# Will this change to a Trainium2 kernel pass its check?

The kernel runs 4 model parts in a row (aimv2, gmlpb, mamba370, rnnt) on the 8 cores of one Trainium2 chip. It is written with Tile and Bass and kept as a source tree under src/, which a build step joins into one file. The check builds it, runs it in the instruction-level simulator with the race detector on, and compares the outputs with a reference. The source before the change passes.

## The change

~~~diff
--- a/src/aimv2/attention.py
+++ b/src/aimv2/attention.py
@@ -59,7 +59,7 @@
                 qkv_weight(k, WEIGHTS[i], w[WEIGHTS[i]])
         k.stream.issue("wo0")
         k.core = nc.sync.partition_id()
-        k.stream.issue("up2")
+        k.stream.issue("up1")
         k.pool.hold(nc.tensor, ready)
         k.pool.hold(nc.scalar, ready)
         k.pool.hold(nc.vector, ready)
@@ -83,41 +83,38 @@
                     at = [int(n) for n in name[len(kind):].split("_")]
                     (attend.turned if kind == "T" and len(at) == 2 else steps[kind])(*at)
         pid = nc.gpsimd.partition_id()
+        run(FRONT)
+        permuted = permute(k)
         rows = vectors.load(k, vector_lane, pid)
-        run(FRONT)
+        filled = k.pool.n
         s.need(nc.gpsimd, "SQ7")
         k.pool.hold(nc.gpsimd)
         consts.rest(k)
         k.pool.hold(nc.gpsimd)
-        permute(k, range(4, 8))
-        permuted = k.pool.n
         s.need(nc.gpsimd, "SC9")
         own = own_rows(k, own_lane, pid)
         run(frames())
         turn, banks = Turn(k), [k.bank[b] for b in range(5) if b != attend.bank["P8"]]
         s.need(nc.tensor, "X9_2", "C9_0")
-        k.pool.hold(nc.tensor, permuted)
         vector_lane.hold(nc.tensor, rows)
+        k.pool.hold(nc.tensor, filled)
         spread = vectors.spread_out(k, k.bank[5], vectors.spread(k, k.bank[5]))
-        turn.tiles(banks, 4)
+        turned = turn.tiles(banks, 0)
         k.pe.hold(nc.sync)
-        k.stream.issue("gate3")
-        s.need(nc.gpsimd, "V9", "q2")
-        permute(k, range(4))
-        left = k.pool.n
-        vector_lane.hold(nc.gpsimd, rows)
-        turned = [turn.copy(nc.vector, k.dve) for _ in range(4)]
+        k.stream.issue("gate2")
+        turned = turn.tiles(banks, 4)
         k.act.hold(nc.tensor, spread)
         s.need(nc.tensor, "PD1", "PD2", "CN2")
         columns = vectors.turn(k, k.bank[5:7])
         warm(k, k.bank[7], 5)
-        finished(k, ["wp0", "wp1", "prow"], (k.pool, left), (vector_lane, rows))
-        finished(k, "wposT", turned[-1])
+        finished(k, ["wp0", "wp1"], (k.pool, permuted))
+        finished(k, "prow", (vector_lane, rows))
+        finished(k, "wposT", *turned)
         finished(k, "send1a", s.at["PD1"])
         finished(k, "send1b", s.at["PD2"])
         finished(k, ["rows", "cols", "urows", "ucols"], (vector_lane, rows), (k.dve, columns))
         finished(k, ["brows", "blhs", "spread", "h0"], (vector_lane, rows), (k.act, spread))
         finished(k, ["xo_0", "xo_1"], (own_lane, own))
-        finished(k, [f"bank{b}" for b in range(8)], (k.pe, k.pe.n), turned[-1], (k.dve, columns), (k.act, spread))
+        finished(k, [f"bank{b}" for b in range(8)], (k.pe, k.pe.n), *turned, (k.dve, columns), (k.act, spread))
         behind(k)
 
--- a/src/aimv2/dense.py
+++ b/src/aimv2/dense.py
@@ -7,14 +7,13 @@
 from src.common.section import behind as ending, finished, section
 from src.gmlpb import dense_in, offset
 from src.gmlpb.loads import constants
-from src.gmlpb.position import Turn
 from src.mamba370 import weights
-EARLY = 3
+EARLY = 4
 ISSUE = {1: "down01", 2: "win1", 4: "win2", 5: "down10"}
 def dense(k):
     nc = k.nc
     with section(k, "aimv2_dense"):
-        own, turn = Own(k), Turn(k)
+        own = Own(k)
         sums = Steps(k)
         for h in (1, 0):
             for c in range(4):
@@ -31,7 +30,6 @@
         k.stream.issue("wpg")
         ready = [own.last_turn(k.bank[6])]
         own.root()
-        turn.tiles(k.bank[4:6], 0)
         for lane, c in ready:
             lane.hold(nc.tensor, c)
         gate_up.ahead(k, 0, (k.bank[0], k.bank[1]))
@@ -39,8 +37,6 @@
         gate_up.ahead(k, 1, (k.bank[2], k.bank[3]))
         k.stream.take(nc.vector)
         nc.scalar.preload_act_table_set(SILU)
-        for _ in range(2):
-            copied = turn.copy(nc.scalar, k.act)
         def behind(g):
             if g in ISSUE:
                 k.stream.issue(ISSUE[g])
@@ -51,7 +47,6 @@
         ready = gate_up.gate_up(k, ready, behind)
         nc.scalar.preload_act_table_set(LN_EXP)
         k.act(nc.scalar.activation(k["hf"][:], k["spread"][:, vectors.A_LOG], ACT.Exp))
-        copied[0].hold(nc.tensor, copied[1])
         k.dve.hold(nc.tensor, ready[-2])
         weights.tap_diagonals(k)
         pieces = [(k.bank[6], slice(0, 384)), (k.bank[4], slice(384, 512))]
@@ -81,19 +76,14 @@
         for lane, c in added:
             lane.hold(nc.tensor, c)
         counts = dense_in.first_half(k, banks)
-        k.act.hold(nc.tensor, done[1])
-        turn.tiles(seconds[0:2], 2)
         pairs = (k.bank[6], k.bank[4]), seconds[0:2]
         sums = gate_up.later(k, 0, pairs[0])
         k.pe.hold(nc.sync, sums[1])
         k.stream.issue("wout1")
         gelued = list(dense_in.gelu_first(k, counts, banks))
-        for _ in range(2):
-            turned = turn.copy(nc.vector, k.dve)
-        turned[0].hold(nc.tensor, turned[1])
+        k.act.hold(nc.tensor, done[1])
         gate_up.later(k, 1, pairs[1], 0, EARLY)
         end = gate_up.later_out(k, 0, pairs[0], sums)
-        finished(k, "wposT", turned)
         for b, c in zip((0, 3, 1, 2), [done[2], *gelued]):
             finished(k, f"bank{b}", (k.act, c))
         finished(k, ["bank4", "bank6", "hid"], (k.dve, end))
--- a/src/gmlpb/plan.py
+++ b/src/gmlpb/plan.py
@@ -1,8 +1,8 @@
-from src.common.arena import CONST, EXTRA, RECV
+from src.common.arena import CONST, EXTRA, RECV, RING, SLOT
 from src.common.arena import WORK as W
 from src.common.dims import ABC, BF16, CORES, F32
 from src.gmlpb.config import DIM, HALF, OURS, RUN, RUNS, T, TILES
-WPP = [W + 12352, W + 13888, W + 16640, W + 18176, *(EXTRA + 1536 * i for i in range(4))]
+WPP = [*(RING + 13 * SLOT + 1536 * i for i in range(4)), *(EXTRA + 1536 * i for i in range(4))]
 PLAN = {
     **{f"wpp{i}": (WPP[i], [ABC, RUNS, CORES * RUN], BF16) for i in range(8)},
     "y1": (W + 15552, [ABC, DIM], BF16),
--- a/src/gmlpb/position.py
+++ b/src/gmlpb/position.py
@@ -1,8 +1,8 @@
 from src.common.dims import ABC, BF16
 from src.gmlpb.config import RUN, RUNS
-def permute(k, tiles):
+def permute(k):
     g, copy = k.nc.gpsimd, k.nc.gpsimd.tensor_copy
-    for t in tiles:
+    for t in range(8):
         name = f"wp{t // 4}"
         k.stream.ready(g, name)
         src, out = k[name][:, t % 4, :], k[f"wpp{t}"][:].rearrange("p q (c t) -> p q c t", t=RUN)
@@ -10,21 +10,22 @@
         copy(out[:, :, :, 0:10], src[:, 0:480].rearrange("p (i c j) -> p j c i", i=10, c=8))
         copy(out[:, 0:4, :, 10], src[:, 480:512].rearrange("p (c r) -> p r c", c=8))
         copy(out[:, 4:6, :, 10], last[:, :, 0:2].rearrange("p c r -> p r c"))
-        k.pool(copy(out[:, :, :, 11:16], last[:, :, 2:32].rearrange("p c (t q) -> p q c t", q=RUNS)))
+        c = k.pool(copy(out[:, :, :, 11:16], last[:, :, 2:32].rearrange("p c (t q) -> p q c t", q=RUNS)))
+    return c
 class Turn:
     def __init__(self, k):
-        self.k, self.open = k, []
+        self.k, self.at = k, []
     def tiles(self, banks, first):
-        k = self.k
-        for t, bank in enumerate(banks, first):
+        k, nc = self.k, self.k.nc
+        for i, bank in enumerate(banks):
+            t = first + i
+            if len(self.at) >= len(banks):
+                lane, c = self.at[-len(banks)]
+                lane.hold(nc.tensor, c)
             ps = bank[:].bitcast(BF16)[:, 0:RUNS * ABC].rearrange("p (q t) -> p q t", q=RUNS)
             for q in range(RUNS):
-                last = k.nc.tensor.transpose(ps[:, q], k[f"wpp{t}"][:, q, :], k["ident"][0:ABC, 0:ABC])
-            self.open.append((t, ps, k.pe(last)))
-    def copy(self, engine, lane):
-        k = self.k
-        t, ps, count = self.open.pop(0)
-        k.pe.hold(engine, count)
-        copy = engine.copy if engine is k.nc.scalar else engine.tensor_copy
-        return lane, lane(copy(k["wposT"][:, :, ABC * t:ABC * t + ABC], ps))
+                last = nc.tensor.transpose(ps[:, q], k[f"wpp{t}"][:, q, :], k["ident"][0:ABC, 0:ABC])
+            k.pe.hold(nc.vector, k.pe(last))
+            self.at.append((k.dve, k.dve(nc.vector.tensor_copy(k["wposT"][:, :, ABC * t:ABC * t + ABC], ps))))
+        return self.at[-1:]
 
~~~

## Review

The change moves wpp0 to wpp3 into the ring area from slot 13 on, moves all permutes to the front and turns all eight tiles in attention. This read of src/aimv2/attention.py asks what order the gpsimd, tensor and stream work has there today.

~~~text
$ cat -n src/aimv2/attention.py | sed -n '1,80p'
1	from src.aimv2.attend import Attend
2	from src.aimv2.config import TILES
3	from src.aimv2.loads import gain, own_rows, qkv_weight, x_tile
4	from src.aimv2.norm import Norm
5	from src.aimv2.qkv import Heads
6	from src.common import consts, vectors
7	from src.common.dims import LN_EXP
8	from src.common.lanes import Steps
9	from src.common.pe import warm
10	from src.common.section import behind, finished, section
11	from src.gmlpb.position import Turn, permute
12	WEIGHTS = {1: "k", 2: "q", 3: "v"}
13	FRONT = ("SQ0", "SQ1", "RT0", "SC0", "RT1", "T0", "SC1", "T1", "D0", "SQ2", "Wk", "D1", "RT2", "SC2", "k0a", "SQ3", "T2", "Wq", "RT3", "Ek0a",
14	         "D2", "q0a", "SC3", "SQ5", "T3", "Eq0a", "SQ4", "D3", "RT4", "SQ6", "SC4", "k0b", "SC5", "Ek0b", "T4", "SQ7", "q0b", "SQ8", "D4", "T5",
15	         "Eq0b", "RT6", "SC6", "D5", "SC7", "T6", "V0", "D6", "SQ9", "T7", "V1", "RT8", "D7", "SC8", "V2", "SC9", "T8", "D8", "V3", "T9", "k1", "D9",
16	         "Ek1", "EV0", "M0_0", "R0_0", "k2", "Ek2", "M0_1", "R0_1", "M0_2", "R0_2", "G0", "M1_0", "R1_0", "M1_1", "R1_1")
17	BEHIND = {0: ("V4", "V5"), 1: ("V6", "V7", "V8", "V9"), 2: ("q1",), 5: ("q2",), 6: ("CP0",), 10: ("CP1",)}
18	ACT_FIRST = {7: ("CN0",)}
19	ACT_AMONG = {2: ("EV1", "EV2"), 3: ("Eq1",), 6: ("Eq2",)}
20	DVE_EARLY = {7: ("PD0",)}
21	DVE_LAST = {5: ("CL0",), 9: ("CL1",)}
22	def frames():
23	    out = []
24	    for f in range(TILES + 1):
25	        here, before, last = f < TILES, f >= 1, f >= 2
26	        out += ACT_FIRST.get(f, ())
27	        if here and f > 1:
28	            out += [f"{step}{f}_{j}" for j in range(2) for step in "MR"]
29	        out += DVE_EARLY.get(f, ())
30	        if before:
31	            out += [f"X{f - 1}_0", *ACT_AMONG.get(f, ())]
32	        if last:
33	            out += [f"T{f - 2}_0", f"C{f - 2}_0", f"T{f - 2}_1"]
34	        if before:
35	            out += [f"X{f - 1}_1", f"X{f - 1}_2"]
36	        if last:
37	            out.append(f"C{f - 2}_1")
38	        if here and f:
39	            out += [f"M{f}_2", f"R{f}_2", f"G{f}"]
40	        out += DVE_LAST.get(f, ())
41	        if f >= 3:
42	            out.append(f"P{f - 3}")
43	        out += BEHIND.get(f, ())
44	    return out + ["CN1", "CL2", "T9_0", "C9_0", "T9_1", "C9_1", "PD1", "P8", "CP2", "CN2", "P9", "PD2"]
45	def attention(k):
46	    nc = k.nc
47	    with section(k, "aimv2_attention"):
48	        s = Steps(k)
49	        norm, attend = Norm(k, s), Attend(k, s, range(5))
50	        heads = Heads(k, s)
51	        nc.scalar.preload_act_table_set(LN_EXP)
52	        ready = consts.first(k)
53	        ga, w, own_lane, vector_lane = k.io[TILES], dict(zip("kqv", k.io[TILES + 1:TILES + 4])), k.io[TILES + 4], k.io[TILES + 5]
54	        for i in range(TILES):
55	            x_tile(k, i)
56	            if i == 0:
57	                gain(k, ga)
58	            if i in WEIGHTS:
59	                qkv_weight(k, WEIGHTS[i], w[WEIGHTS[i]])
60	        k.stream.issue("wo0")
61	        k.core = nc.sync.partition_id()
62	        k.stream.issue("up2")
63	        k.pool.hold(nc.tensor, ready)
64	        k.pool.hold(nc.scalar, ready)
65	        k.pool.hold(nc.vector, ready)
66	        warm(k, k.bank[7], 8)
67	        ga.hold(nc.gpsimd)
68	        s.mark("ga", k.pool, nc.gpsimd.tensor_copy(k["ga"][:], k["garows"][:]))
69	        heads.scale("v", w["v"], nc.gpsimd, k.pool)
70	        steps = {"SQ": norm.square, "RT": norm.root, "SC": norm.scale, "D": norm.drain, "V": heads.values, "EV": heads.values_out,
71	                 "M": attend.scores, "R": attend.reduce, "G": attend.gather, "X": attend.weights, "T": norm.turn, "C": attend.copy, "P": attend.product,
72	                 "CL": attend.close, "CP": attend.spread, "CN": attend.spread_out, "PD": attend.place}
73	        def run(names):
74	            for name in names:
75	                if name in ("Wk", "Wq"):
76	                    heads.scale(name[1], w[name[1]], nc.vector, k.dve)
77	                elif name[0] in "kq":
78	                    heads.project(name)
79	                elif name[0:2] in ("Ek", "Eq"):
80	                    heads.project_out(name[1:])
~~~

The printed lines put the copy of garows into ga and heads.scale of v on gpsimd ahead of FRONT, partition_id on sync, and wo0 and up2 on the stream. This read asks how attention.py ends and what the section's finishing lines are.

~~~text
$ cat -n src/aimv2/attention.py | sed -n '80,125p'
80	                    heads.project_out(name[1:])
81	                else:
82	                    kind = name.rstrip("0123456789_")
83	                    at = [int(n) for n in name[len(kind):].split("_")]
84	                    (attend.turned if kind == "T" and len(at) == 2 else steps[kind])(*at)
85	        pid = nc.gpsimd.partition_id()
86	        rows = vectors.load(k, vector_lane, pid)
87	        run(FRONT)
88	        s.need(nc.gpsimd, "SQ7")
89	        k.pool.hold(nc.gpsimd)
90	        consts.rest(k)
91	        k.pool.hold(nc.gpsimd)
92	        permute(k, range(4, 8))
93	        permuted = k.pool.n
94	        s.need(nc.gpsimd, "SC9")
95	        own = own_rows(k, own_lane, pid)
96	        run(frames())
97	        turn, banks = Turn(k), [k.bank[b] for b in range(5) if b != attend.bank["P8"]]
98	        s.need(nc.tensor, "X9_2", "C9_0")
99	        k.pool.hold(nc.tensor, permuted)
100	        vector_lane.hold(nc.tensor, rows)
101	        spread = vectors.spread_out(k, k.bank[5], vectors.spread(k, k.bank[5]))
102	        turn.tiles(banks, 4)
103	        k.pe.hold(nc.sync)
104	        k.stream.issue("gate3")
105	        s.need(nc.gpsimd, "V9", "q2")
106	        permute(k, range(4))
107	        left = k.pool.n
108	        vector_lane.hold(nc.gpsimd, rows)
109	        turned = [turn.copy(nc.vector, k.dve) for _ in range(4)]
110	        k.act.hold(nc.tensor, spread)
111	        s.need(nc.tensor, "PD1", "PD2", "CN2")
112	        columns = vectors.turn(k, k.bank[5:7])
113	        warm(k, k.bank[7], 5)
114	        finished(k, ["wp0", "wp1", "prow"], (k.pool, left), (vector_lane, rows))
115	        finished(k, "wposT", turned[-1])
116	        finished(k, "send1a", s.at["PD1"])
117	        finished(k, "send1b", s.at["PD2"])
118	        finished(k, ["rows", "cols", "urows", "ucols"], (vector_lane, rows), (k.dve, columns))
119	        finished(k, ["brows", "blhs", "spread", "h0"], (vector_lane, rows), (k.act, spread))
120	        finished(k, ["xo_0", "xo_1"], (own_lane, own))
121	        finished(k, [f"bank{b}" for b in range(8)], (k.pe, k.pe.n), turned[-1], (k.dve, columns), (k.act, spread))
122	        behind(k)
~~~

This search asks where RING, SLOT, EXTRA and wpp occur in the whole of src, so that the owners of the new bytes can be found.

~~~text
$ grep -rnE 'RING|SLOT|EXTRA|wpp' src
src/main.py:25:    k.stream = Stream(k, schedule.LOADS, schedule.SLOT)
src/aimv2/plan.py:2:from src.common.arena import CONST, EXTRA, RECV
src/aimv2/plan.py:24:    "send1b": (EXTRA + 6144, [128, 8, D], BF16),
src/schedule.py:16:SLOT = [*range(14), 1,
src/common/arena.py:8:RING = 86 * KB
src/common/arena.py:9:SLOT = 8 * KB
src/common/arena.py:10:SLOTS = 14
src/common/arena.py:11:EXTRA = RING + SLOT * SLOTS
src/common/stream.py:1:from src.common.arena import RING, SLOT, SLOTS
src/common/stream.py:7:        self.lane = [Lane(k.tc, f"slot{s}") for s in range(SLOTS + 1)]
src/common/stream.py:24:        return self.k.place(name, RING + SLOT * s, shape)
src/gmlpb/plan.py:1:from src.common.arena import CONST, EXTRA, RECV
src/gmlpb/plan.py:5:WPP = [W + 12352, W + 13888, W + 16640, W + 18176, *(EXTRA + 1536 * i for i in range(4))]
src/gmlpb/plan.py:7:    **{f"wpp{i}": (WPP[i], [ABC, RUNS, CORES * RUN], BF16) for i in range(8)},
src/gmlpb/position.py:8:        src, out = k[name][:, t % 4, :], k[f"wpp{t}"][:].rearrange("p q (c t) -> p q c t", t=RUN)
src/gmlpb/position.py:22:                last = k.nc.tensor.transpose(ps[:, q], k[f"wpp{t}"][:, q, :], k["ident"][0:ABC, 0:ABC])
src/mamba370/plan.py:1:from src.common.arena import CONST, EXTRA, RECV
src/mamba370/plan.py:35:    "send5_0": (EXTRA + 6144, [128, CORES, AB], BF16),
src/mamba370/plan.py:36:    "send5_1": (EXTRA + 7168, [128, CORES, AB], BF16),
~~~

The search showed RING at 86 KB, slots of 8 KB and EXTRA after 14 of them, so wpp0 to wpp3 move into slot 13. This read asks how the stream places, issues, waits for and releases slots.

~~~text
$ cat -n src/common/stream.py | sed -n '1,80p'
1	from src.common.arena import RING, SLOT, SLOTS
2	from src.common.lanes import Lane
3	from src.common.section import finished
4	class Stream:
5	    def __init__(self, k, loads, slots):
6	        self.k, self.loads, self.next = k, loads, 0
7	        self.lane = [Lane(k.tc, f"slot{s}") for s in range(SLOTS + 1)]
8	        self.slot = {load[0]: s for load, s in zip(loads, slots, strict=True)}
9	        self.holder, self.freed = {}, set()
10	        self.credit, self.arrival = {}, {}
11	        k.lanes += self.lane
12	        k.loose |= set(self.lane)
13	    def restart(self):
14	        self.credit, self.arrival = {}, {}
15	    def take(self, engine):
16	        name, shape, _ = self.loads[self.next]
17	        s = self.slot[name]
18	        old = self.holder.get(s)
19	        assert old is None or old in self.freed, f"{name} would overwrite {old}, which is still in use"
20	        for lane, count in self.credit.pop(s, ()):
21	            lane.hold(engine, count)
22	        self.holder[s] = name
23	        self.next += 1
24	        return self.k.place(name, RING + SLOT * s, shape)
25	    def issue(self, upto):
26	        k = self.k
27	        while upto not in self.holder.values() or self.holder[self.slot[upto]] != upto:
28	            name, _, parts = self.loads[self.next]
29	            t, lane = self.take(k.nc.sync), self.lane[self.slot[name]]
30	            for where, src in parts(k):
31	                lane.dma(k.nc.sync.dma_start(out=t[where], in_=src))
32	            self.arrival[name] = lane.n
33	            finished(k, name, (lane, lane.n))
34	    def ready(self, engine, *names):
35	        for name in names:
36	            if name in self.arrival:
37	                self.lane[self.slot[name]].hold(engine, self.arrival[name])
38	    def release(self, name, lane, count, last=True, also=()):
39	        s = self.slot[name]
40	        arrived = [(self.lane[s], self.arrival[name])] if name in self.arrival else []
41	        finished(self.k, name, *arrived, (lane, count), *also)
42	        if last:
43	            self.credit[s] = ((lane, count), *also)
44	            self.freed.add(name)
~~~

The search showed that slots come from schedule.SLOT. This read of src/schedule.py asks which load uses slot 13 and when.

~~~text
$ cat -n src/schedule.py | sed -n '1,60p'
1	from src.aimv2 import loads as aimv2_loads
2	from src.aimv2.attention import attention
3	from src.aimv2.dense import dense
4	from src.common import exchange, outputs
5	from src.gmlpb import loads as gmlpb_loads
6	from src.gmlpb.config import RUN
7	from src.gmlpb.dense_out import dense_out
8	from src.gmlpb.spatial import spatial
9	from src.mamba370 import loads as mamba_loads
10	from src.mamba370.sequence import sequence
11	from src.rnnt.last import last
12	from src.rnnt import loads as rnnt_loads
13	LOADS = [*gmlpb_loads.POSITION, *aimv2_loads.FIRST, *mamba_loads.W_IN, *aimv2_loads.DOWN[0],
14	         *gmlpb_loads.W_IN, gmlpb_loads.W_OUT[0], aimv2_loads.DOWN[1][0], gmlpb_loads.W_OUT[1], aimv2_loads.DOWN[1][1], mamba_loads.W_OUT[2], aimv2_loads.DOWN[1][2],
15	         *mamba_loads.W_OUT[:2], *rnnt_loads.GATES[2:], *rnnt_loads.GATES[:2], *rnnt_loads.DENSE]
16	SLOT = [*range(14), 1,
17	        0, 2, 3,
18	        4, 5, 6,
19	        7, 0, 2, 14,
20	        8, 10, 9,
21	        0, 11, 13, 12,
22	        2, 7, 1, 14,
23	        10, 3, 13, 12, 0]
24	def run(k):
25	    attention(k)
26	    turn = "R e S t -> S e R t"
27	    exchange.send(k, (k["recv1a"][:], k["send1a"][:], turn), (k["recv1b"][:], k["send1b"][:], turn))
28	    dense(k)
29	    exchange.send(k, (k["recv2"][:], k["gvn"][:].rearrange("p (s f) -> p s f", s=8), f"R (t q) S f -> S (R t) q f;t={RUN}"))
30	    spatial(k)
31	    exchange.send(k, *[(k[f"recv3_{q}"][:], k[f"send3_{q}"][:], "R f S t -> S f R t") for q in range(2)])
32	    dense_out(k)
33	    exchange.send(k, (k["recv4"][:], k["send4"][:], "R p q l -> S p R q l"))
34	    arrived = k.nc.gpsimd.tensor_copy(k["ghalf"][0:1, 0:1], k["recv4"][0:1, 0, 0, 0:1])
35	    early = outputs.gather_early(k, arrived)
36	    sequence(k)
37	    exchange.send(k, *[(k[f"recv5_{f}"][:], k[f"send5_{f}"][:], "R p S l -> S p R l") for f in range(2)])
38	    arrived = k.nc.gpsimd.tensor_copy(k["ghalf"][0:1, 1:2], k["recv5_1"][0:1, 0, 0:1])
39	    with k.tc.issue_after(arrived.ins):
40	        exchange.send(k, *[(k[f"recvb_{i}"][:], k[f"sendb_{i}"][:], "R p S q l -> S p R q l") for i in range(2)])
41	    outputs.store_early(k, *early)
42	    last(k)
43	    outputs.late(k, arrived)
~~~

The stream imports finished from section.py. This read asks how finished, behind and section order the sections and how a tile is held.

~~~text
$ cat -n src/common/section.py | sed -n '1,70p'
1	from contextlib import contextmanager
2	@contextmanager
3	def section(k, name):
4	    for lane in k.lanes:
5	        lane.restart()
6	    k.stream.restart()
7	    k.used, k.early, done = {}, {}, {}
8	    with k.tc.tile_critical(name=name, done=done):
9	        yield
10	        ends = [(lane, lane.n) for lane in k.lanes if lane.n and lane not in k.loose]
11	        for tensor_name, tensor in k.used.items():
12	            for lane, count in k.early.get(tensor_name, ends):
13	                done.setdefault((lane.sem, count), []).append(tensor[:])
14	        for lane in k.lanes:
15	            if lane.n:
16	                done.setdefault((lane.sem, lane.n), [])
17	    k.used = None
18	def finished(k, names, *at):
19	    last = {}
20	    for lane, count in at:
21	        last[lane] = max(count, last.get(lane, 0))
22	    at = tuple(last.items())
23	    for n in [names] if isinstance(names, str) else names:
24	        k.early[n] = at
25	def behind(k):
26	    t = k["scrap"]
27	    k.dve(k.nc.vector.memset(t[0:1, 0:1], 0.0))
28	    k.act(k.nc.scalar.copy(t[32:33, 0:1], k["eps"][32:33, :]))
29	    if k.pool.n:
30	        k.pool.hold(k.nc.gpsimd)
31	        k.pool(k.nc.gpsimd.memset(t[64:65, 0:1], 0.0))
~~~

The printed schedule gives slot 13 to the fourteenth load and to two later ones. This read of src/aimv2/loads.py asks which names make up FIRST and DOWN.

~~~text
$ cat -n src/aimv2/loads.py | sed -n '1,80p'
1	import concourse.bass as bass
2	from src.common.dims import A, AB, ABC, B, C, D
3	ALL = slice(None)
4	def _cols(name, lo, n, k0=0, k1=1024):
5	    return lambda k: [(ALL, k.ins[name][k0:k1, lo:lo + n].rearrange("(k p) n -> p k n", p=128))]
6	def _two(lo, n):
7	    return lambda k: [((ALL, i), k.ins[f"aimv2_w_{m}"][:, lo:lo + n].rearrange("(k p) n -> p k n", p=128)) for i, m in enumerate(("gate", "up"))]
8	def _down(n, j, cnt):
9	    return lambda k: [((ALL, slice(0, cnt)), k.ins["aimv2_w_down"][1024 * j:1024 * j + 128 * cnt, 512 * n:512 * n + 512].rearrange("(k p) n -> p k n", p=128))]
10	FIRST = [(f"wo{j}", [128, 4, 1024], _cols("aimv2_w_o", 0, 1024, 512 * j, 512 * j + 512)) for j in range(2)]
11	for _j in range(5):
12	    FIRST += [(f"{m}{_j}", [128, 8, 512], _cols(f"aimv2_w_{m}", 512 * _j, 512)) for m in ("gate", "up")]
13	FIRST += [("gu5", [128, 2, 8, 256], _two(2560, 256))]
14	DOWN = [[(f"down{n}{j}", [128, 8, 512], _down(n, j, cnt)) for j, cnt in enumerate((8, 8, 6))] for n in range(2)]
15	def x_tile(k, i):
16	    k.io[i].dma(k.nc.sync.dma_start(out=k[f"xt{i}"][:], in_=k.ins["aimv2_x"][128 * i:128 * i + 128, :]))
17	def gain(k, lane):
18	    lane.dma(k.nc.sync.dma_start(out=k["garows"][:], in_=k.ins["aimv2_g_a"].rearrange("(p k) -> p k", k=8)))
19	def qkv_weight(k, n, lane):
20	    lane.dma(k.nc.sync.dma_start(out=k["wqkv"][:, "qkv".index(n)], in_=k.ins[f"aimv2_w_{n}"].rearrange("(p k) n -> p k n", k=8)))
21	def own_rows(k, lane, pid):
22	    nc, x, abc, d = k.nc, k.ins["aimv2_x"], k["xo_0"], k["xo_1"]
23	    lane.dma(nc.gpsimd.dma_start(out=abc[0:A, :], in_=x[0:480, :].rearrange("(i r) f -> i r f", i=10)[:, bass.ds(pid * 6, 6), :]))
24	    for out, lo, hi, n in ((abc[A:AB, :], 480, 512, B), (abc[AB:ABC, :], 512, 768, C)):
25	        lane.dma(nc.gpsimd.dma_start(out=out, in_=x[lo:hi, :][bass.ds(pid * n, n), :]))
26	    for n in range(2):
27	        lane.dma(nc.gpsimd.dma_start(out=d[D * n:D * n + D, :], in_=x[768:1280, 512 * n:512 * n + 512][bass.ds(pid * D, D), :]))
28	    return lane.n
~~~

The fourteenth load is up4 in slot 13. The new code waits on tensor for filled, taken before consts.rest. This read of src/common/consts.py asks what consts.rest writes.

~~~text
$ cat -n src/common/consts.py | sed -n '1,70p'
1	from src.common.arena import CONST
2	from src.common.dims import ALU, BF16, F32
3	PLAN = {
4	    "ident": (CONST, [128, 128], BF16),
5	    "ones": (CONST + 256, [128, 128], BF16),
6	    "causal": (CONST + 512, [128, 128], BF16),
7	    "eps": (CONST + 2944, [128, 1], F32),
8	    "fold": (CONST + 2976, [128, 128], F32),
9	    "scrap": (CONST + 5184, [128, 1], F32),
10	    "causalf": (CONST + 5504, [128, 128], F32),
11	    "onef": (CONST + 6016, [128, 1], F32),
12	    "heads": (CONST + 6048, [12, 4], BF16),
13	}
14	def _fill(k, name, value):
15	    k.nc.gpsimd.memset(k[name][:], value)
16	def _diagonals(k, name, fill, step=128):
17	    t, g = k[name][:], k.nc.gpsimd
18	    c = k.pool(g.memset(t, 0.0))
19	    k.pool.hold(g, c)
20	    for shift in range(step - 128, 128, step):
21	        c = k.pool(g.affine_select(out=t, in_=t, compare_op=ALU.not_equal, fill=fill, base=shift, pattern=[[-1, 128]], channel_multiplier=1))
22	        k.pool.hold(g, c)
23	    return c
24	def _causal(k, name):
25	    t, g = k[name][:], k.nc.gpsimd
26	    k.pool.hold(g, k.pool(g.memset(t, 1.0)))
27	    k.pool(g.affine_select(out=t, in_=t, compare_op=ALU.is_ge, fill=0.0, base=0, pattern=[[1, 128]], channel_multiplier=-1))
28	def first(k):
29	    _fill(k, "eps", 1e-5)
30	    _fill(k, "ones", 1.0)
31	    return _diagonals(k, "ident", 1.0)
32	def rest(k):
33	    _fill(k, "onef", 1.0)
34	    t, g = k["heads"][:], k.nc.gpsimd
35	    k.pool.hold(g, k.pool(g.memset(t, 0.0)))
36	    for shift in (0, -4, -8):
37	        k.pool.hold(g, k.pool(g.affine_select(out=t, in_=t, compare_op=ALU.not_equal, fill=1.0, base=shift, pattern=[[-1, 4]], channel_multiplier=1)))
38	    _diagonals(k, "fold", 1.0, 64)
39	    _causal(k, "causal")
40	    _causal(k, "causalf")
~~~

This read of src/common/vectors.py asks what vectors.load, spread, spread_out and turn write and read, since load now runs after FRONT and the permutes.

~~~text
$ cat -n src/common/vectors.py | sed -n '1,80p'
1	import concourse.bass as bass
2	from src.common.arena import CONST, RECV
3	from src.common.dims import BF16, F32, SEQ
4	from src.common.pe import flip, flip_out
5	FIRST = {"gmlpb_g_a0": 0, "gmlpb_b_a0": 4, "mamba370_g_a": 8, "mamba370_g_o": 16, "taps": 32, "rnnt_g_m": 48, "rnnt_b_m": 52, "rnnt_b_mup": 56,
6	         "rnnt_b_in": 72, "rnnt_b_o": 84, "aimv2_g_m": 88, "own_g_o": 96}
7	ROWS = 98
8	DT_BIAS, A_LOG, SKIP, B_S = slice(0, 4), slice(4, 8), slice(8, 10), slice(10, 202)
9	PLAN = {
10	    "rows": (CONST + 3488, [ROWS, 128], BF16),
11	    "cols": (CONST + 768, [128, ROWS], F32),
12	    "urows": (CONST + 4032, [14, 128], BF16),
13	    "ucols": (CONST + 4384, [128, 14], F32),
14	    "brows": (RECV + 10240, [65, 202], BF16),
15	    "blhs": (RECV + 10752, [65, 128], BF16),
16	    "spread": (CONST + 4672, [128, 202], BF16),
17	    "prow": (RECV + 8704, [128, 768], BF16),
18	    "hf": (CONST + 4352, [128, 4], F32),
19	    "h0": (CONST + 1664, [SEQ, 512], BF16),
20	    "ghalf": (CONST + 4640, [128, 4], F32),
21	}
22	def column(k, name, n):
23	    return k["cols"][:, FIRST[name]:FIRST[name] + n]
24	def load(k, lane, pid):
25	    nc, ins, rows = k.nc, k.ins, k["rows"]
26	    start = nc.gpsimd.dma_start
27	    for name, at, cols in (("brows", slice(0, 65), slice(0, 202)), ("blhs", slice(0, 65), slice(0, 128))):
28	        c = k.pool(nc.gpsimd.memset(k[name][at, cols], 0.0))
29	    k.pool.hold(nc.gpsimd, c)
30	    for row, cols in ((0, slice(0, 128)), (32, slice(0, 64)), (64, slice(64, 128))):
31	        k.pool(nc.gpsimd.memset(k["blhs"][row:row + 1, cols], 1.0))
32	    for name, lo in FIRST.items():
33	        if name == "own_g_o":
34	            lane.dma(start(out=rows[lo:lo + 2, :], in_=ins["mamba370_g_o"][bass.ds(pid * 256, 256)].rearrange("(k p) -> k p", p=128)))
35	        elif name != "taps":
36	            src = ins[name].rearrange("(k p) -> k p", p=128)
37	            lane.dma(start(out=rows[lo:lo + src.shape[0], :], in_=src))
38	    taps, lo = ins["mamba370_taps"], FIRST["taps"]
39	    for f in range(2):
40	        lane.dma(start(out=rows[lo + 4 * f:lo + 4 * f + 4, :], in_=taps[:, bass.ds(pid * 256 + 128 * f, 128)]))
41	        lane.dma(start(out=rows[lo + 8 + 4 * f:lo + 12 + 4 * f, :], in_=taps[:, 2048 + 128 * f:2176 + 128 * f]))
42	    b_in = ins["gmlpb_b_in0"][0:1536]
43	    lane.dma(start(out=k["urows"][0:8, :], in_=b_in.rearrange("(c f) -> c f", f=192)[:, 0:128]))
44	    lane.dma(start(out=k["urows"][8:12, :].rearrange("j (h f) -> j h f", h=2), in_=b_in.rearrange("(j h f) -> j h f", h=2, f=192)[:, :, 128:192]))
45	    g, b = (ins[f"gmlpb_{n}_s0"][bass.ds(pid * 192, 192)] for n in "gb")
46	    lane.dma(start(out=k["urows"][12:13, :], in_=g[0:128].unsqueeze(0)))
47	    for i in range(2):
48	        lane.dma(start(out=k["urows"][13:14, 64 * i:64 * i + 64], in_=g[128:192].unsqueeze(0)))
49	    lane.dma(start(out=k["brows"][0:1, B_S], in_=b.unsqueeze(0)))
50	    lane.dma(start(out=k["prow"][96:97, :], in_=ins["gmlpb_b_pos0"].rearrange("t o -> o t")))
51	    for n, cols in (("dt_bias", DT_BIAS), ("a_log", A_LOG)):
52	        lane.dma(start(out=k["brows"][0:1, cols], in_=ins[f"mamba370_{n}"].unsqueeze(0)))
53	    for i in range(2):
54	        lane.dma(start(out=k["brows"][32 + 32 * i:33 + 32 * i, SKIP], in_=ins["mamba370_skip"].rearrange("(f i) -> i f", i=2)[i:i + 1], allow_slow_non_contiguous=True))
55	    lane.dma(start(out=k["h0"][:], in_=ins["rnnt_h0"]))
56	    return lane.n
57	def spread(k, bank):
58	    return k.pe(k.nc.tensor.matmul(bank[:, 0:202], k["blhs"][:], k["brows"][:], start=True, stop=True))
59	def spread_out(k, bank, count):
60	    k.pe.hold(k.nc.scalar, count)
61	    k.act.hold(k.nc.scalar, k.act(k.nc.scalar.copy(k["spread"][:], bank[:, 0:202])))
62	    return k.act(k.nc.scalar.copy(k["spread"][96:97, B_S], k["ones"][96:97, 0:1].to_broadcast([1, 192])))
63	def turn(k, banks):
64	    view, c = flip(k, banks[0], k["rows"], ROWS, 1)
65	    flip_out(k, k["cols"][:].unsqueeze(1), view, c)
66	    view, c = flip(k, banks[1], k["urows"], 14, 1)
67	    return flip_out(k, k["ucols"][:].unsqueeze(1), view, c)
~~~

consts.rest writes onef, heads, fold, causal and causalf, and the spread matmul reads blhs and brows only, so filled suffices there. The banks used by the turns depend on attend.bank. This read of src/aimv2/attend.py asks who last reads each bank before the turns write it.

~~~text
$ cat -n src/aimv2/attend.py | sed -n '1,80p'
1	from src.aimv2.config import BLOCKS, CLASSES, TILES
2	from src.aimv2.plan import NP, NT
3	from src.aimv2.qkv import chunk
4	from src.common.dims import A, ACT, ALU, AX, BF16, CORES, STEPS
5	TURNED, SUMS = (5, 6), 7
6	HALVES = (0, 4, TILES)
7	def block(t):
8	    return next(b for b, (c0, n) in enumerate(BLOCKS) if c0 <= 128 * t < c0 + n)
9	class Attend:
10	    def __init__(self, k, s, banks):
11	        self.k, self.s, self.banks, self.turn, self.bank = k, s, banks, 0, {}
12	    def take(self, name, reader):
13	        b = self.bank[name] = self.banks[self.turn % len(self.banks)]
14	        self.turn += 1
15	        self.s.take(self.k.nc.tensor, b, reader)
16	        return self.k.bank[b]
17	    def scores(self, t, j):
18	        k, s, nc, (c0, n) = self.k, self.s, self.k.nc, BLOCKS[j]
19	        s.need(nc.tensor, chunk("q", t), *sorted({chunk("k", r) for r in range(c0 // 128, (c0 + n) // 128)}))
20	        bank = self.take(f"M{t}_{j}", f"X{t}_{j}")
21	        s.mark(f"M{t}_{j}", k.pe, nc.tensor.matmul(bank[:, 0:n], k["qT"][:, 128 * t:128 * t + 128], k["kT"][:, c0:c0 + n], start=True, stop=True))
22	    def reduce(self, t, j):
23	        k, s, n = self.k, self.s, BLOCKS[j][1]
24	        s.need(k.nc.vector, f"M{t}_{j}")
25	        s.mark(f"R{t}_{j}", k.dve, k.nc.vector.tensor_reduce(k["mx"][:, t, j:j + 1], k.bank[self.bank[f"M{t}_{j}"]][:, 0:n], AX.X, ALU.max, negate=True))
26	    def gather(self, t):
27	        k, s, mx = self.k, self.s, self.k["mx"]
28	        s.need(k.nc.vector, *[f"R{t}_{j}" for j in range(3)])
29	        s.mark(f"G{t}", k.dve, k.nc.vector.scalar_tensor_tensor(k["nm"][:, t:t + 1], mx[:, t, 0:1], mx[:, t, 1:2], mx[:, t, 2:3], ALU.min, ALU.min))
30	    def weights(self, t, j):
31	        k, s, nc, (c0, n) = self.k, self.s, self.k.nc, BLOCKS[j]
32	        s.need(nc.scalar, f"G{t}")
33	        if j == 0:
34	            s.take(nc.scalar, f"p{t % NP}", f"T{t}_1")
35	        src = k.bank[self.bank[f"M{t}_{j}"]][:, 0:n]
36	        s.mark(f"X{t}_{j}", k.act, nc.scalar.activation(k[f"p{t % NP}"][:, c0:c0 + n], src, ACT.Exp, bias=k["nm"][:, t:t + 1], accum_out=k["sums"][:, t, j:j + 1]))
37	    def turned(self, t, h):
38	        k, s, nc, bank = self.k, self.s, self.k.nc, TURNED[h]
39	        s.need(nc.tensor, f"X{t}_{2 * h}")
40	        s.take(nc.tensor, bank, f"C{t}_{h}")
41	        ps = k.bank[bank][:].bitcast(BF16)
42	        for i, r in enumerate(range(*HALVES[h:h + 2])):
43	            last = nc.tensor.transpose(ps[:, 128 * i:128 * i + 128], k[f"p{t % NP}"][:, 128 * r:128 * r + 128], k["ident"][:])
44	        s.mark(f"T{t}_{h}", k.pe, last)
45	    def copy(self, t, h):
46	        k, s, nc = self.k, self.s, self.k.nc
47	        engine, lane, copy = (nc.vector, k.dve, nc.vector.tensor_copy) if h else (nc.scalar, k.act, nc.scalar.copy)
48	        s.need(engine, f"T{t}_{h}")
49	        s.take(engine, f"pT{t % NT}_{h}", f"P{t}")
50	        lo, hi = HALVES[h:h + 2]
51	        src = k.bank[TURNED[h]][:].bitcast(BF16)[:, 0:128 * (hi - lo)].rearrange("p (r q) -> p r q", q=128)
52	        s.mark(f"C{t}_{h}", lane, copy(k[f"pT{t % NT}"][:, lo:hi, :], src))
53	    def product(self, t):
54	        k, s, nc, b = self.k, self.s, self.k.nc, block(t)
55	        s.need(nc.tensor, f"C{t}_0", f"C{t}_1", "EV0", "EV1", "EV2")
56	        at = 128 * t - BLOCKS[b][0]
57	        if at == 0 and b < 2:
58	            s.take(nc.tensor, SUMS, f"PD{b}")
59	            self.sums = k.bank[SUMS]
60	        elif at == 0:
61	            self.sums = self.take(f"P{t}", f"PD{b}")
62	        for r in range(TILES):
63	            last = nc.tensor.matmul(self.sums[:, at:at + 128], k["v"][:, r, :], k[f"pT{t % NT}"][:, r, :], start=r == 0, stop=r == TILES - 1)
64	        s.mark(f"P{t}", k.pe, last)
65	    def close(self, b):
66	        k, s, nc, (c0, n) = self.k, self.s, self.k.nc, BLOCKS[b]
67	        t0, t1 = c0 // 128, (c0 + n) // 128
68	        s.need(nc.vector, *[f"X{t}_{j}" for t in range(t0, t1) for j in range(3)])
69	        k.dve.hold(nc.vector, k.dve(nc.vector.tensor_reduce(k["rinv"][:, t0:t1], k["sums"][:, t0:t1, 0:3], AX.X, ALU.add)))
70	        k.dve.hold(nc.vector, k.dve(nc.vector.reciprocal(k["rinv"][:, t0:t1], k["rinv"][:, t0:t1])))
71	        s.take(nc.vector, "diag", f"CP{b}")
72	        shape = [128, t1 - t0, 128]
73	        ident, rinv = k["ident"][:].unsqueeze(1).to_broadcast(shape), k["rinv"][:, t0:t1].unsqueeze(2).to_broadcast(shape)
74	        s.mark(f"CL{b}", k.dve, nc.vector.tensor_tensor(k["diag"][:, 0:t1 - t0, :], ident, rinv, ALU.mult))
75	    def spread(self, b):
76	        k, s, cnt = self.k, self.s, BLOCKS[b][1] // 128
77	        s.need(k.nc.tensor, f"CL{b}")
78	        s.take(k.nc.tensor, TURNED[1], f"CN{b}")
79	        s.mark(f"CP{b}", k.pe, k.nc.tensor.matmul(k.bank[TURNED[1]][:, 0:128 * cnt], k["ones"][:], k["diag"][:, 0:cnt, :], start=True, stop=True))
80	    def spread_out(self, b):
~~~

The slot 13 bytes pass from wpp0 to wpp3 in attention to up4 in a later section through Tile's section tracking. This search asks which docs lines say how tile_critical and done order overlapping tensors.

~~~text
$ grep -rnE 'tile_critical|done=' docs
(library or docs, not printed)
~~~

The docs search pointed to 02-tile.md lines 118 to 160. This read asks how sections with done order the reuse of slot 13 bytes.

~~~text
$ cat -n docs/trainium-docs/programming-models/02-tile.md | sed -n '116,166p'
(library or docs, not printed)
~~~

For sections with done=, 02-tile.md says that two tensors count as aliases if alloc_sbuf_tensor_at gave them bytes in common and their name arguments differ; two placements with one name, or a tensor whose SBTensorHandle the kernel builds itself, do not. Between bodies, and where a body begins or ends, Tile orders accesses to aliases as it does overlapping accesses to one tensor; the order of instructions inside a body is left to the kernel. This likely covers slot 13.

## Verdict

1. The change permutes and turns all eight tiles in attention, moves wpp0 to wpp3 to slot 13, moves loads up2 and gate3 out of attention, and raises EARLY to 4.
2. Slot 13 weighs most. schedule.py places up4 there; attention now stops at gate2, so up4 is issued in a later section. wpp0 to wpp3 have no finished entry, so section.py line 12 gives them the ends that line 10 lists for every engine lane, and Tile orders the aliases.
3. filled is taken after vectors.load and covers the permutes and blhs; consts.rest writes nothing that spread or the turns read. DMA rows are held.
4. Before each of tiles 4 to 7, tensor holds at[-4], the vector copy of the same bank; X9_2 covers the first four. The copies run in order on vector, so the last count covers wposT.

Forecast: passes.

## The check

~~~text
tile_stack_aimv2_gmlpb_mamba370_rnnt.py: 51 modules, 2267 lines
Relative error of output 0 in the simulator: 3.613e-03
Relative error of output 1 in the simulator: 5.555e-03
Relative error of output 2 in the simulator: 7.398e-03
Relative error of output 3 in the simulator: 8.639e-03
1 passed
~~~

## What the pass rests on

The changed kernel passed, which matches the verdict. The one wait that guards bank reuse between the two groups of turns is the hold in Turn.tiles. This run asks whether the kernel fails without it.

Attention turns tiles 0 to 3 and then 4 to 7 through the same four PSUM banks. The hold in Turn.tiles makes tensor wait until vector has copied a bank into wposT before the next six transposes overwrite it. The printed lines of attention.py between the two groups put only a sync hold and an issue there, which give tensor no other wait on vector. Without it the transposes of tile 4 and the copy of tile 0 use one bank with no order, so the race detector should report a data race.

~~~diff
--- a/src/gmlpb/position.py
+++ b/src/gmlpb/position.py
@@ -21,7 +21,7 @@
             t = first + i
             if len(self.at) >= len(banks):
                 lane, c = self.at[-len(banks)]
-                lane.hold(nc.tensor, c)
+                pass
             ps = bank[:].bitcast(BF16)[:, 0:RUNS * ABC].rearrange("p (q t) -> p q t", q=RUNS)
             for q in range(RUNS):
                 last = nc.tensor.transpose(ps[:, q], k[f"wpp{t}"][:, q, :], k["ident"][0:ABC, 0:ABC])
~~~

PSUM bank conflict: the build should pass, and the run should stop with PsumBankConflict on one of the banks 0 to 4, between a tensor transpose of the second group and a vector tensor_copy into wposT.

~~~text
tile_stack_aimv2_gmlpb_mamba370_rnnt.py: 51 modules, 2267 lines
E   concourse.bass_interp.WorkerRaceCondition: Worker process crashed during simulation: 1 (exit code 1), 2 (exit code 1), 3 (exit code 1), 4 (exit code 1), 5 (exit code 1), 6 (exit code 1), 7 (exit code 1), 8 (exit code 1)
E   Worker 1 raised bass_rust.PsumBankConflict: PSUM bank conflict (core 0): PE WRITE(bank1) and the earlier DVE READ(bank1) both use PSUM bank 1, partitions 0-31, and nothing orders them: the earlier instruction is DVE instruction #88 and engine PE is only synchronized with DVE instructions through #84. Two engines may not access one 2048-byte PSUM bank within the same 32-partition quadrant at the same time, reads included and whether or not their bytes overlap (here partitions 0-127 on DVE and 0-127 on PE): the bank is one single-ported RAM per partition and the hardware does not arbitrate. On trn2 the NEFF runs to completion and NRT reports TRAINIUM_NC_ERROR_TYPE_PSUM_COLLISION (NRT_EXEC_COMPLETED_WITH_ERR, code 1004), a colliding read can return corrupted data and a colliding Activation or DVE write is mostly dropped; measured for every pairing of a PE write, an Activation read or write and a DVE read or write in one block, clean across quadrants and across banks. Order the two with a semaphore wait, or put them on different banks. (neuron-cc's scheduler fences such pairs, in a p
E   Prior Instruction I-1248 : DVE TensorCopy wait:S[pe]>=94 out=[dt.bfloat16@timed_kernel/wposT_1247_set:[[4608, 128], [768, 6], [1, 96]]] in=[dt.bfloat16@bank1_set:[[1024, 128], [1, 576]]]  update:S[dve]++1 layer=timed_kernel
E   Current Instruction I-1276 :  PE Matmult out=[dt.bfloat16@bank1_set:[[1024, 128], [1, 96]]] in=[dt.bfloat16@timed_kernel/ident_101_set:[[128, 96], [1, 96]], dt.bfloat16@timed_kernel/wpp4_539_set:[[768, 96], [1, 128]]] start_tensor_calc=True stop_tensor_calc=True is_transpose=True tile_size=(128, 128) tile_position=(0, 0)  layer=timed_kernel
E   Prior READ AP: PhysicalAccessPattern(ap=[[1024, 128], [1, 576]], offset=0, dtype=dt.bfloat16, dynamic_ap_info=None, memref='bank1', memsetref='bank1_set', shape_register=None, bass_ap=None)
E   Current WRITE AP: PhysicalAccessPattern(ap=[[1024, 128], [1, 96]], offset=0, dtype=dt.bfloat16, dynamic_ap_info=None, memref='bank1', memsetref='bank1_set', shape_register=None, bass_ap=None)
E   Prior Instruction Traceback:
E     File "test_sim_stack_aimv2_gmlpb_mamba370_rnnt.py", line 1161, in test_tile_stack_aimv2_gmlpb_mamba370_rnnt
E       _rtest()
E     File "test_sim_stack_aimv2_gmlpb_mamba370_rnnt.py", line 867, in test_tile_stack_aimv2_gmlpb_mamba370_rnnt
E       _ret = tile_stack_aimv2_gmlpb_mamba370_rnnt_kernel(tc, ins, outs)
E     File "src/main.py:26, in tile_stack_aimv2_gmlpb_mamba370_rnnt_kernel
E       schedule__run(k)
E     File "src/schedule.py:25, in schedule__run
E       aimv2_attention__attention(k)
E     File "src/aimv2/attention.py:102, in aimv2_attention__attention
E       turned = turn.tiles(banks, 0)
E     File "src/gmlpb/position.py:29, in tiles
E       self.at.append((k.dve, k.dve(nc.vector.tensor_copy(k["wposT"][:, :, common_dims__ABC * t:common_dims__ABC * t + common_dims__ABC], ps))))
E   Current Instruction Traceback:
E     File "test_sim_stack_aimv2_gmlpb_mamba370_rnnt.py", line 1161, in test_tile_stack_aimv2_gmlpb_mamba370_rnnt
E       _rtest()
E     File "test_sim_stack_aimv2_gmlpb_mamba370_rnnt.py", line 867, in test_tile_stack_aimv2_gmlpb_mamba370_rnnt
E       _ret = tile_stack_aimv2_gmlpb_mamba370_rnnt_kernel(tc, ins, outs)
E     File "src/main.py:26, in tile_stack_aimv2_gmlpb_mamba370_rnnt_kernel
E       schedule__run(k)
E     File "src/schedule.py:25, in schedule__run
E       aimv2_attention__attention(k)
E     File "src/aimv2/attention.py:105, in aimv2_attention__attention
E       turned = turn.tiles(banks, 4)
E     File "src/gmlpb/position.py:27, in tiles
E       last = nc.tensor.transpose(ps[:, q], k[f"wpp{t}"][:, q, :], k["ident"][0:common_dims__ABC, 0:common_dims__ABC])
E   (The other workers' errors are in this exception's `raised`, and on stderr.)
1 failed
~~~

## Why

In the changed kernel, Turn.tiles in src/gmlpb/position.py sends tiles 0 to 3 and then 4 to 7 through the same four PSUM banks. Before a bank's second use, tensor waits on the dve semaphore for that bank's tensor_copy into wposT. With that hold removed, all 8 workers raised; worker 1 reported PsumBankConflict: nothing ordered the transpose of wpp4 into bank1 behind the earlier vector read of bank1. The runs do not isolate the move of wpp0 to wpp3 into slot 13, the shifted loads or EARLY = 4.

To carry away: where tensor wrote again, within one section, a bank that vector had copied into wposT, it first held on a vector copy count in the versions that passed, and without that hold in attention the run failed.

Read before the verdict: src/aimv2/attention.py:1-80, src/aimv2/attention.py:80-125, src/common/stream.py:1-80, src/schedule.py:1-60, src/common/section.py:1-70, src/aimv2/loads.py:1-80, src/common/consts.py:1-70, src/common/vectors.py:1-80, src/aimv2/attend.py:1-80, docs/trainium-docs/programming-models/02-tile.md:116-166.
